# Will this change to a Trainium2 kernel pass its check?

The kernel runs 3 model parts in a row (loftr, wavlm, wan) on the 8 cores of one Trainium2 chip. It is written with Tile and Bass and kept as a source tree under src/, which a build step joins into one file. The check builds it, runs it in the instruction-level simulator with the race detector on, and compares the outputs with a reference. The source before the change passes.

## The change

~~~diff
--- a/src/schedule.py
+++ b/src/schedule.py
@@ -34,9 +34,10 @@
         wan_loads.mem_rows(s, n, ins)
         wan_loads.cross_columns(s, n, ins)
         wan_loads.bias_rows(s.late, nc.sync, n, ins)
-        loftr_front.later_loads(s, l, ins, ("o",))
     wavlm.zeros(h, k, w)
     exchange.scatter(tc, (l["l_got"][:, :], l["l_send"][:, :]), pattern=exchange.ROWS)
+    with s.block(h, "stream_loftr_o", gate=l["l_got"]):
+        loftr_front.later_loads(s, l, ins, ("o", "mup"))
     loftr.queries(h, k, l)
     with h.section("small_wavlm", [s.late]):
         wavlm_loads.small_loads(h, s.late, nc.scalar, k, w, ins)
@@ -47,55 +48,55 @@
     with h.section("small_wan", [s.late]):
         wan_loads.vector_rows(h, s.late, nc.scalar, k["rows2"], ins)
     with s.block(h, "stream_wavlm", gate=l["l_pab"]):
-        loftr_front.later_loads(s, l, ins, ("mup", "mdown"))
+        loftr_front.later_loads(s, l, ins, ("mdown",))
         wavlm_loads.loads(s, w, ins, ("k", "v", "q"))
+        wan_loads.slot_columns(h, s, n, ins)
     loftr.closing(h, k, l, n)
     with s.block(h, "stream_wavlm_o"):
         wavlm_loads.loads(s, w, ins, ("o",))
-    exchange.quiet_gather(
-        tc, n["n_kv2g"][:, :, :, :, :].rearrange("p t a r c -> p (t a) r c"), flat(n["n_kvs2"], "p t a c -> p (t a) c"),
-        "R p j c -> S p j R c", l["l_pab"][:, :])
     wavlm.vector_table(h, k, w)
     wan.cond(h, k, n)
     wavlm.project(h, s, k, w, l["l_y"], l["l_y"][:, :, 0:NA])
     exchange.gather(tc, (flat(w["w_kg"]), flat3(w["w_ks"])), (w["w_vg"][:, :, :], w["w_vs"][:, :]))
     loftr.rows_out(h, k, l)
-    wan.cross_keys(h, k, n)
-    wan.keep_warm(h, k, 8)
+    wan.keep_warm(h, k, 14)
+    exchange.quiet_gather(
+        tc, n["n_kv2g"][:, :, :, :, :].rearrange("p t a r c -> p (t a) r c"), flat(n["n_kvs2"], "p t a c -> p (t a) c"),
+        "R p j c -> S p j R c", w["w_vg"][:, :, :])
     wavlm.attention(h, s, k, w, l["l_y"], l["l_y"][:, :, 0:NA])
     with s.block(h, "stream_mod", gate=w["w_vg"], small=s.late):
+        wavlm_loads.ffn_loads(s, w, ins)
         wan_loads.mod_columns(s, n, ins, 0)
         wan_loads.mod_columns(s, n, ins, 1)
-        wavlm_loads.ffn_loads(s, w, ins)
         wan_loads.late_small(h, s.late, nc.sync, n, ins)
     exchange.gather(tc, *((flat(w[f"w_xg{c}"]), flat3(w[f"w_nb{c}"])) for c in range(2)))
     wan.modulation(h, k, n)
+    wan.cross_keys(h, k, n)
     exchange.gather(tc, (n["n_modg"][:, :].rearrange("p (r c) -> p r c", r=8), n["n_msend"][:, :]), stream="mod")
     exchange.quiet_gather(tc, y0_all[:, :, :], l["l_ynat"][:, :], "R p f -> S R p f", w["w_xg1"][:, :, :, :])
     with s.block(h, "stream_slots", gate=w["w_xg1"]):
-        wan_loads.slot_columns(h, s, n, ins)
-        wan_loads.square(s, n, ins, "cq", range(0, 1))
+        wan_loads.square(s, n, ins, "cq", range(0, 3))
     wavlm.feed_forward(h, k, w)
     exchange.scatter(tc, *((flat(w[f"w_parts{c}"]), flat(w[f"w_part{c}"])) for c in range(2)))
     wan.spread(h, k, n)
     wan.fold(h, n, range(0, 6))
     wan.keep_warm(h, k, 8)
     with s.block(h, "stream_o", gate=w["w_parts1"]):
-        wan_loads.square(s, n, ins, "cq", range(1, 3))
+        wan_loads.square(s, n, ins, "o", range(0, 2))
     wavlm.finish(h, k, w)
     wan.input_norm(h, k, n, w)
     exchange.gather(tc, (flat(n["n_ng"]), flat3(n["n_wn"])))
     wan.rope_tables(h, k, n)
     with s.block(h, "stream_cq", gate=n["n_ng"]):
         wan_loads.square(s, n, ins, "cq", range(3, 4))
-        wan_loads.square(s, n, ins, "o", range(0, 1))
+        wan_loads.square(s, n, ins, "o", range(2, 3))
     wan.keep_warm(h, k, 8)
     wan.queries_keys(h, k, n)
     exchange.gather(tc, (n["n_sg"][:, :], n["n_srow"][:, :]), pattern="R p f -> S (R p) f")
     wan.values_rope(h, k, n)
     wan.keep_warm(h, k, 6, bank=5)
     with s.block(h, "stream_co", gate=n["n_sg"]):
-        wan_loads.square(s, n, ins, "o", range(1, 4))
+        wan_loads.square(s, n, ins, "o", range(3, 4))
         wan_loads.square(s, n, ins, "co", range(0, 2))
     wan.self_attention(h, k, n)
     exchange.scatter(tc, (flat(n["n_recv"]), flat(n["n_send"])))
--- a/src/wan/selfatt.py
+++ b/src/wan/selfatt.py
@@ -40,43 +40,56 @@
         if u >= 3:
             act.wait(pe, turned[u - 3])
         exps.append(softmax.row_exp(h, h.bank[u][:, :], p[:, u % 3, :], neg[:, u : u + 1], tot[:, u : u + 1], scale=t["n_rq"][:, u : u + 1]))
-    def turn(u):
+    def divided(u):
         dve.wait(act, exps[u])
         dve.then(nc.vector.reciprocal(tot[:, u : u + 1], tot[:, u : u + 1]))
-        ready = dve.up(nc.vector.tensor_scalar(p[:, u % 3, :], p[:, u % 3, :], tot[:, u : u + 1], None, ALU.mult))
-        pe.wait(dve, ready)
+        ready.append(dve.up(nc.vector.tensor_scalar(p[:, u % 3, :], p[:, u % 3, :], tot[:, u : u + 1], None, ALU.mult)))
+    def turn(u):
+        pe.wait(dve, ready[u])
         if u >= 2:
-            pe.wait(*moved[u - 2])
+            pe.wait(act, moved[u - 2])
         view = h.bank[6 + u % 2][:, 0:256].bitcast(BF16)
         for rt in range(4):
             ins = nc.tensor.transpose(view[:, rt * 128 : rt * 128 + 128], p[:, u % 3, rt * 128 : rt * 128 + 128], k["ident"][:, :])
         turned[u] = pe.up(ins)
-        lane, copy = (act, nc.scalar.copy) if u % 2 else (dve, nc.vector.tensor_copy)
-        lane.wait(pe, turned[u])
-        moved[u] = (lane, lane.up(copy(t["n_pT"][:, :, u * 128 : u * 128 + 128], view.rearrange("p (r t) -> p r t", r=4))))
+    def move(u):
+        act.wait(pe, turned[u])
+        view = h.bank[6 + u % 2][:, 0:256].bitcast(BF16)
+        moved[u] = act.up(nc.scalar.copy(t["n_pT"][:, :, u * 128 : u * 128 + 128], view.rearrange("p (r t) -> p r t", r=4)))
+    ready = []
     maximum(0)
     maximum(1)
+    divided(0)
     turn(0)
     maximum(2)
+    divided(1)
     turn(1)
+    move(0)
     maximum(3)
+    divided(2)
+    move(1)
     turn(2)
     maximum(4)
+    divided(3)
+    move(2)
     turn(3)
     maximum(5)
-    for u in (2, 3):
-        pe.wait(*moved[u])
+    divided(4)
+    move(3)
+    turn(4)
+    pe.wait(act, moved[3])
     for rt in range(4):
         ins = nc.tensor.matmul(h.bank[0][:, :], lhsT=t["n_v"][:, rt, 0:128], rhs=t["n_pT"][:, rt, 0:512], start=rt == 0, stop=rt == 3)
     mixed = pe.up(ins)
-    turn(4)
+    divided(5)
+    move(4)
     turn(5)
+    move(5)
     act.wait(pe, mixed)
     send = t["n_send"]
     act.up(nc.scalar.activation(
         send[:, :, 0, :], h.bank[0][:, :].rearrange("p (s t) -> p s t", s=8), ACT.Identity, bias=t["n_bslot"][:, VA : VA + 1]))
-    for u in (4, 5):
-        pe.wait(*moved[u])
+    pe.wait(act, moved[5])
     for rt in range(4):
         ins = nc.tensor.matmul(h.bank[1][:, 0:256], lhsT=t["n_v"][:, rt, 128:256], rhs=t["n_pT"][:, rt, 512:768], start=rt == 0, stop=rt == 3)
     dve.wait(pe, pe.up(ins))
~~~

## Review

The diff adds a stream block, moves loads between blocks, moves a gather and changes its gate in schedule.py, and rewrites the turn order in src/wan/selfatt.py. This look reads lines 1 to 80 of the schedule: which order do the blocks, the gathers and the tile users have before the change?

~~~text
$ cat -n src/schedule.py | sed -n '1,80p'
1	from src.common import consts, exchange
2	from src.common.arena import Arena, BF16
3	from src.common.lanes import Hands, Lane
4	from src.common.stream import Stream
5	from src.loftr import front as loftr_front
6	from src.loftr import layer as loftr
7	from src.loftr import plan as loftr_plan
8	from src.loftr.config import NA, NB
9	from src.wan import layer as wan
10	from src.wan import loads as wan_loads
11	from src.wan import plan as wan_plan
12	from src.wavlm import layer as wavlm
13	from src.wavlm import plan as wavlm_plan
14	from src.wavlm import qkv as wavlm_loads
15	def flat(t, pattern="p a b c -> p a (b c)"):
16	    return t[:, :, :, :].rearrange(pattern)
17	def flat3(t):
18	    return t[:, :, :].rearrange("p a b -> p (a b)")
19	def run(tc, ins, outs):
20	    nc = tc.nc
21	    arena = Arena(nc)
22	    h = Hands(tc)
23	    s = Stream(tc)
24	    s.small, s.rows, s.late, s.v = (Lane(tc, None, n) for n in ("small", "rows", "late", "v"))
25	    k = arena.plan(consts.ROWS)
26	    l, w, n = arena.plan(loftr_plan.ROWS), arena.plan(wavlm_plan.ROWS), arena.plan(wan_plan.ROWS)
27	    ins = {name: v[:] for name, v in ins.items()}
28	    ins["table"] = nc.inline_tensor(consts.table_data(), name="table_in")[:, :]
29	    ins["percore"] = nc.inline_tensor(consts.per_core_data().reshape(8 * 128, consts.PER_CORE), name="percore_in")[:, :]
30	    y0_all = nc.dram_tensor("y0_all", [8, 80, 768], BF16)
31	    y1_all = nc.dram_tensor("y1_all", [8, 64, 768], BF16)
32	    loftr.opening(h, s, k, l, ins)
33	    with s.block(h, "stream_loftr", small=s.late):
34	        wan_loads.mem_rows(s, n, ins)
35	        wan_loads.cross_columns(s, n, ins)
36	        wan_loads.bias_rows(s.late, nc.sync, n, ins)
37	        loftr_front.later_loads(s, l, ins, ("o",))
38	    wavlm.zeros(h, k, w)
39	    exchange.scatter(tc, (l["l_got"][:, :], l["l_send"][:, :]), pattern=exchange.ROWS)
40	    loftr.queries(h, k, l)
41	    with h.section("small_wavlm", [s.late]):
42	        wavlm_loads.small_loads(h, s.late, nc.scalar, k, w, ins)
43	    loftr.prefix(h, k, l)
44	    exchange.scatter(tc, (l["l_pab"][:, :], l["l_pre"][:, :]), pattern=exchange.ROWS)
45	    loftr.inside(h, k, l)
46	    wan.mem_columns(h, k, n)
47	    with h.section("small_wan", [s.late]):
48	        wan_loads.vector_rows(h, s.late, nc.scalar, k["rows2"], ins)
49	    with s.block(h, "stream_wavlm", gate=l["l_pab"]):
50	        loftr_front.later_loads(s, l, ins, ("mup", "mdown"))
51	        wavlm_loads.loads(s, w, ins, ("k", "v", "q"))
52	    loftr.closing(h, k, l, n)
53	    with s.block(h, "stream_wavlm_o"):
54	        wavlm_loads.loads(s, w, ins, ("o",))
55	    exchange.quiet_gather(
56	        tc, n["n_kv2g"][:, :, :, :, :].rearrange("p t a r c -> p (t a) r c"), flat(n["n_kvs2"], "p t a c -> p (t a) c"),
57	        "R p j c -> S p j R c", l["l_pab"][:, :])
58	    wavlm.vector_table(h, k, w)
59	    wan.cond(h, k, n)
60	    wavlm.project(h, s, k, w, l["l_y"], l["l_y"][:, :, 0:NA])
61	    exchange.gather(tc, (flat(w["w_kg"]), flat3(w["w_ks"])), (w["w_vg"][:, :, :], w["w_vs"][:, :]))
62	    loftr.rows_out(h, k, l)
63	    wan.cross_keys(h, k, n)
64	    wan.keep_warm(h, k, 8)
65	    wavlm.attention(h, s, k, w, l["l_y"], l["l_y"][:, :, 0:NA])
66	    with s.block(h, "stream_mod", gate=w["w_vg"], small=s.late):
67	        wan_loads.mod_columns(s, n, ins, 0)
68	        wan_loads.mod_columns(s, n, ins, 1)
69	        wavlm_loads.ffn_loads(s, w, ins)
70	        wan_loads.late_small(h, s.late, nc.sync, n, ins)
71	    exchange.gather(tc, *((flat(w[f"w_xg{c}"]), flat3(w[f"w_nb{c}"])) for c in range(2)))
72	    wan.modulation(h, k, n)
73	    exchange.gather(tc, (n["n_modg"][:, :].rearrange("p (r c) -> p r c", r=8), n["n_msend"][:, :]), stream="mod")
74	    exchange.quiet_gather(tc, y0_all[:, :, :], l["l_ynat"][:, :], "R p f -> S R p f", w["w_xg1"][:, :, :, :])
75	    with s.block(h, "stream_slots", gate=w["w_xg1"]):
76	        wan_loads.slot_columns(h, s, n, ins)
77	        wan_loads.square(s, n, ins, "cq", range(0, 1))
78	    wavlm.feed_forward(h, k, w)
79	    exchange.scatter(tc, *((flat(w[f"w_parts{c}"]), flat(w[f"w_part{c}"])) for c in range(2)))
80	    wan.spread(h, k, n)
~~~

The schedule shows the order: slot_columns moves from the block stream_slots (line 76) up to stream_wavlm, cq and o slots move earlier, and n_kv2g is gathered later. Where does src/wan/plan.py, imported at line 11, place the tiles these loads fill?

~~~text
$ cat -n src/wan/plan.py | sed -n '1,80p'
1	from src.common.arena import BF16, F32
2	ROWS = [
3	    ("n_wmod", [128, 12, 1152], BF16, "W1", 36864),
4	    *((f"n_wo{q}", [128, 3, 1536], BF16, "W1", 9216 * q) for q in range(4)),
5	    *((f"n_wcq{q}", [128, 3, 1536], BF16, "W1", 36864 + 9216 * q) for q in range(4)),
6	    *((f"n_wco{q}", [128, 3, 1536], BF16, "W2", 9216 * q) for q in range(4)),
7	    ("n_wup", [128, 12, 560], BF16, "W1", 0),
8	    ("n_wdown", [112, 5, 1536], BF16, "W1", 13440),
9	    *((f"n_hg{c}", [128, 8, 3, 64], BF16, "W1", 36864 + 3072 * c) for c in range(4)),
10	    *((f"n_part{c}", [128, 8, 3, 64], BF16, "W1", 49152 + 3072 * c) for c in range(4)),
11	    *((f"n_parts{c}", [128, 8, 3, 64], BF16, "W1", 61440 + 3072 * c) for c in range(4)),
12	    ("n_raw", [128, 12, 3, 256], BF16, "W1", 0),
13	    ("n_wckv", [128, 12, 384], BF16, "WM", 18432),
14	    ("n_wf", [128, 6, 6, 128], BF16, "WF", 0),
15	    ("n_mem", [128, 2, 1536], BF16, "W2", 36864),
16	    ("n_memT", [128, 12, 256], BF16, "W2", 27648),
17	    ("n_junk", [128, 1536], BF16, "W1", 66048),
18	    ("n_junk32", [128, 2, 3, 128], F32, "W2", 30720),
19	    ("n_kvs2", [128, 2, 2, 192], BF16, "AC", 31232),
20	    ("n_kv2g", [128, 2, 2, 8, 192], BF16, "WM", 0),
21	    ("n_k2T", [128, 12, 256], BF16, "WM", 12288),
22	    ("n_modg", [128, 72], F32, "CK", 15456),
23	    ("n_mods", [128, 72], F32, "CK", 15744),
24	    ("n_sc", [128, 12], BF16, "CK", 16032),
25	    ("n_mod0", [128, 12], BF16, "CK", 16064),
26	    ("n_bslot", [128, 8], F32, "CK", 16096),
27	    ("n_btmp", [128, 6], F32, "CK", 16320),
28	    ("n_msend", [128, 9], F32, "CK", 16160),
29	    ("n_gg", [128, 12], F32, "CK", 16224),
30	    ("n_r2", [128, 2], F32, "CK", 16288),
31	    ("n_bias", [12, 4, 128], BF16, "CK", 7264),
32	    ("n_bckv", [1, 384], BF16, "CK", 5152),
33	    ("n_wn", [128, 6, 64], BF16, "AC", 29888),
34	    ("n_ng", [128, 8, 6, 64], BF16, "W2", 18432),
35	    ("n_csn", [128, 12, 64], BF16, "W1", 64512),
36	    ("n_dup", [128, 12, 128], BF16, "W2", 24576),
37	    ("n_cs", [128, 2, 768], BF16, "WM", 24576),
38	    ("n_kq", [128, 1792], BF16, "AC", 0),
39	    ("n_rot", [128, 1792], BF16, "AC", 3584),
40	    ("n_sqr", [128, 2, 512], BF16, "AC", 7168),
41	    ("n_t1", [128, 2, 512], BF16, "AC", 9216),
42	    ("n_t2", [128, 2, 512], BF16, "AC", 33472),
43	    ("n_rk", [128, 512], F32, "AC", 11264),
44	    ("n_p", [128, 3, 512], BF16, "AC", 13312),
45	    ("n_v", [128, 4, 256], BF16, "AC", 16384),
46	    ("n_pT", [128, 4, 768], BF16, "WM", 18432),
47	    ("n_srow", [1, 1024], BF16, "AC", 25280),
48	    ("n_sg", [8, 1024], BF16, "AC", 31424),
49	    ("n_neg", [128, 6], F32, "AC", 23296),
50	    ("n_tot", [128, 6], F32, "AC", 23328),
51	    ("n_rq", [128, 6], F32, "AC", 23360),
52	    ("n_send", [128, 8, 2, 64], BF16, "AC", 18432),
53	    ("n_recv", [128, 8, 2, 64], BF16, "AC", 20480),
54	    ("n_mixB", [128, 4, 64], BF16, "AC", 22784),
55	    ("n_x2", [128, 12, 64], F32, "W2", 36864),
56	    ("n_x2b", [128, 12, 64], BF16, "W2", 39936),
57	    ("n_x3", [128, 12, 64], F32, "W2", 41472),
58	    ("n_x3b", [128, 12, 64], BF16, "W2", 44544),
59	    ("n_q2p", [128, 6, 4, 64], BF16, "AC", 0),
60	    ("n_p2", [128, 6, 256], BF16, "AC", 3072),
61	    ("n_pT2", [128, 12, 128], BF16, "AC", 6144),
62	    ("n_cmix", [128, 12, 64], BF16, "AC", 9216),
63	    ("n_c", [128, 12, 64], F32, "AC", 10752),
64	    ("n_sq", [128, 12, 64], BF16, "AC", 13824),
65	    ("n_n", [128, 12, 64], BF16, "AC", 15360),
66	    *((f"n_h3{c}", [128, 3, 64], BF16, "AC", 16896 + 384 * c) for c in range(4)),
67	    ("n_rs", [128, 64], F32, "AC", 22528),
68	    ("n_hid", [112, 5, 512], BF16, "WM", 18432),
69	    ("n_y", [128, 12, 64], BF16, "AC", 0),
70	    ("n_ynat", [128, 768], BF16, "AC", 3072),
71	    ("n_yall", [128, 8, 768], BF16, "WM", 0),
72	]
~~~

The plan puts n_wo0 to n_wo3 at W1 0 to 36864, the n_wcq tiles at W1 from 36864, n_kv2g at WM 0, n_kvs2 at AC 31232 and n_bslot at CK 16096. Which tiles of wavlm_plan, imported in schedule.py line 13, lie in W1, WM, AC and CK over those bytes?

~~~text
$ cat -n src/wavlm/plan.py | sed -n '1,80p'
1	from src.common.arena import BF16, F32
2	ROWS = [
3	    ("w_wk", [128, 6, 768], BF16, "W2", 0),
4	    ("w_wv", [128, 6, 768], BF16, "W2", 9216),
5	    ("w_wq", [128, 6, 768], BF16, "W2", 18432),
6	    ("w_wo", [128, 6, 768], BF16, "W2", 27648),
7	    ("w_wup", [128, 6, 384], BF16, "W2", 36864),
8	    ("w_wdown", [128, 3, 768], BF16, "W2", 41472),
9	    ("w_bias", [6, 5, 128], BF16, "CK", 10336),
10	    ("w_bv", [1, 768], BF16, "CK", 11616),
11	    ("w_mixT", [128, 6, 64], BF16, "CK", 13152),
12	    ("w_vs", [64, 768], BF16, "CK", 13920),
13	    ("w_pos", [128, 6, 256], BF16, "WF", 0),
14	    ("w_qbd", [128, 6, 2, 64], BF16, "WF", 3072),
15	    ("w_vn", [128, 2, 768], BF16, "WF", 4608),
16	    ("w_vg", [64, 8, 768], BF16, "AC", 0),
17	    ("w_kg", [128, 8, 6, 64], BF16, "AC", 12288),
18	    ("w_ks", [128, 6, 64], BF16, "AC", 18432),
19	    ("w_neg", [128, 6], F32, "AC", 19200),
20	    ("w_sum", [128, 6], F32, "AC", 19232),
21	    ("w_x1", [128, 6, 64], F32, "AC", 19456),
22	    ("w_x1b", [128, 6, 64], BF16, "AC", 20992),
23	    ("w_rs", [128, 64], F32, "AC", 21760),
24	    ("w_sq", [128, 6, 64], BF16, "AC", 22016),
25	    ("w_p", [128, 6, 256], BF16, "AC", 25280),
26	    ("w_pT", [128, 12, 128], BF16, "AC", 28352),
27	    ("w_c", [128, 6, 64], F32, "AC", 31424),
28	    ("w_n", [128, 6, 64], F32, "AC", 32960),
29	    *((f"w_nb{c}", [128, 3, 64], BF16, "AC", 34496 + 384 * c) for c in range(2)),
30	    ("w_hid", [128, 3, 512], BF16, "AC", 35264),
31	    *((f"w_xg{c}", [128, 8, 3, 64], BF16, "W2", 3072 * c) for c in range(2)),
32	    *((f"w_part{c}", [128, 8, 3, 64], BF16, "W2", 6144 + 3072 * c) for c in range(2)),
33	    *((f"w_parts{c}", [128, 8, 3, 64], BF16, "W2", 12288 + 3072 * c) for c in range(2)),
34	    ("w_x2", [128, 6, 64], F32, "AC", 25280),
35	    ("w_x2b", [128, 6, 64], BF16, "AC", 26816),
36	    ("w_y", [128, 6, 64], BF16, "AC", 27584),
37	    ("w_ynat", [64, 768], BF16, "AC", 28352),
38	]
~~~

The plan of src/wan/plan.py gives the WAN side of the regions; this look, from the import in schedule.py line 7, asks where loftr_plan, whose tiles l_y, l_ynat, l_pab and l_got appear in the diff, places its tiles and the weights named o, mup and mdown.

~~~text
$ cat -n src/loftr/plan.py | sed -n '1,80p'
1	from src.common.arena import BF16, F32
2	ROWS = [
3	    ("l_wk", [128, 6, 768], BF16, "W1", 0),
4	    ("l_wv", [128, 6, 768], BF16, "W1", 9216),
5	    ("l_wq", [128, 6, 768], BF16, "W1", 18432),
6	    ("l_wo", [128, 6, 768], BF16, "W1", 27648),
7	    ("l_wup", [128, 6, 1536], BF16, "W1", 36864),
8	    ("l_wdown", [128, 12, 768], BF16, "W1", 55296),
9	    ("l_bias", [12, 5, 128], BF16, "CK", 7264),
10	    ("l_bv", [1, 768], BF16, "CK", 8544),
11	    ("l_vrows", [128, 128], BF16, "CK", 10080),
12	    ("l_xrow", [80, 768], BF16, "AC", 1856),
13	    ("l_xT", [128, 6, 80], BF16, "AC", 3392),
14	    ("l_c", [128, 6, 80], F32, "AC", 4352),
15	    ("l_sq", [128, 6, 80], BF16, "AC", 6272),
16	    ("l_rs", [128, 80], F32, "AC", 7232),
17	    ("l_n", [128, 6, 80], BF16, "AC", 7552),
18	    ("l_h", [128, 6, 80], BF16, "AC", 8512),
19	    ("l_kT", [128, 6, 80], BF16, "AC", 9472),
20	    ("l_e1", [128, 480], F32, "AC", 10432),
21	    ("l_e2", [128, 480], F32, "AC", 12352),
22	    ("l_qa", [128, 12, 128], BF16, "WM", 0),
23	    ("l_qb", [128, 12, 128], BF16, "WM", 3072),
24	    ("l_v1", [80, 12, 65], BF16, "AC", 16192),
25	    ("l_knat", [80, 768], BF16, "AC", 17760),
26	    ("l_send", [128, 780], BF16, "AC", 19296),
27	    ("l_got", [128, 780], BF16, "AC", 26496),
28	    ("l_pre", [128, 780], BF16, "AC", 28064),
29	    ("l_pab", [128, 780], BF16, "AC", 29632),
30	    ("l_sm", [80, 12, 128], BF16, "WM", 6144),
31	    ("l_x1", [128, 6, 80], F32, "AC", 36864),
32	    ("l_mix", [80, 768], BF16, "AC", 10432),
33	    ("l_mixT", [128, 6, 80], BF16, "AC", 12352),
34	    ("l_x1b", [128, 6, 80], BF16, "AC", 17760),
35	    ("l_hid", [128, 12, 80], BF16, "AC", 20864),
36	    ("l_y", [128, 6, 80], BF16, "AC", 22784),
37	    ("l_ynat", [80, 768], BF16, "AC", 23744),
38	]
~~~

The three plans show w_c at AC 31424, w_pT at AC 28352 and l_pab at AC 29632 near n_kvs2 at AC 31232, and w_parts1 at W2 15360 below n_ng. In which files are Stream, Lane, the arena and exchange?

~~~text
$ grep -rnE 'def |^class ' src/common
src/common/warm.py:1:def warm(h, k, bank, count):
src/common/warm.py:6:def filler(h, k, bank):
src/common/warm.py:7:    def fill(count):
src/common/arena.py:4:def region_starts():
src/common/arena.py:11:class Arena:
src/common/arena.py:12:    def __init__(self, nc):
src/common/arena.py:17:    def place(self, name, shape, dtype, region, offset=0):
src/common/arena.py:25:    def plan(self, rows):
src/common/stream.py:4:class Stream:
src/common/stream.py:5:    def __init__(self, tc):
src/common/stream.py:11:    def block(self, h, name, gate=None, small=None):
src/common/stream.py:18:    def load(self, dst, src, holds, engine=None):
src/common/stream.py:27:    def halves(self, key, dst, w, parts=2):
src/common/stream.py:33:def weight_view(w):
src/common/lanes.py:3:class Lane:
src/common/lanes.py:4:    def __init__(self, tc, engine, name):
src/common/lanes.py:6:    def up(self, ins, by=1):
src/common/lanes.py:10:    def then(self, ins):
src/common/lanes.py:13:    def wait(self, lane, count):
src/common/lanes.py:16:    def holds(self, *tensors, at=None):
src/common/lanes.py:18:class Hands:
src/common/lanes.py:19:    def __init__(self, tc):
src/common/lanes.py:29:    def me(self, engine):
src/common/lanes.py:34:    def table(self, name):
src/common/lanes.py:37:    def section(self, name, extra=()):
src/common/consts.py:26:def table_data():
src/common/consts.py:44:def per_core_data():
src/common/consts.py:49:def first(h, k):
src/common/consts.py:52:def selectors(h, k):
src/common/consts.py:54:    def pick(name, n):
src/common/consts.py:59:def rest(h, k):
src/common/vectors.py:3:def load_rows(lane, engine, rows, vectors):
src/common/vectors.py:7:def turn(h, cols, rows, first, count, identity, bank):
src/common/ffn.py:4:def up(h, *, x, w, bias, hid, tiles, rows, banks):
src/common/ffn.py:20:def down(h, *, hid, w, part, tiles, rows, banks, have, reuse):
src/common/ffn.py:42:def fold(h, k, *, parts, bias, banks):
src/common/matmul.py:3:def bias_cols(nc, out, bias, pick, tiles, n, first=0):
src/common/matmul.py:8:def weight_cols(nc, bank, w, x, ks, tiles, n, first=0, wait=None, last=True):
src/common/matmul.py:23:def transposes(nc, outs, ins, identity):
src/common/matmul.py:28:def token_rows(nc, banks, x, w, bias, ones, kt, n, width, wait=None):
(55 lines in all)
~~~

The same printed lines of the schedule use Stream from src/common/stream.py at line 4. What do s.block, its gate argument and its small argument make wait, and in which queue do the loads go?

~~~text
$ cat -n src/common/stream.py | sed -n '1,70p'
1	from contextlib import contextmanager
2	from src.common.lanes import Lane
3	RING = 12
4	class Stream:
5	    def __init__(self, tc):
6	        self.tc = tc
7	        self.ring = [Lane(tc, tc.nc.sync, f"ring{i}") for i in range(RING)]
8	        self.turn = 0
9	        self.at = {}
10	    @contextmanager
11	    def block(self, h, name, gate=None, small=None):
12	        with h.section(name, [*self.ring, *([small] if small else [])]):
13	            if gate is not None:
14	                sp = self.tc.nc.sync
15	                h.sp.up(sp.keepalive_nop([sp.lower_ap(gate[:])]))
16	                h.sp.holds(gate)
17	            yield
18	    def load(self, dst, src, holds, engine=None):
19	        lane = self.ring[self.turn % RING]
20	        self.turn += 1
21	        engine = engine or self.tc.nc.sync
22	        if lane.n:
23	            engine.wait_ge(lane.sem, lane.n)
24	        lane.up(engine.dma_start(out=dst, in_=src), 16)
25	        lane.holds(holds, at=lane.n)
26	        return lane, lane.n
27	    def halves(self, key, dst, w, parts=2):
28	        src = weight_view(w)
29	        kt = src.shape[1]
30	        for i in range(parts):
31	            rows = slice(i * kt // parts, (i + 1) * kt // parts)
32	            self.at[(*key, i)] = self.load(dst[:, rows, :], src[:, rows, :], dst)
33	def weight_view(w):
34	    return w.rearrange("(k p) n -> p k n", p=128)
~~~

stream.py lines 12 to 26 show that a block opens a section and that its gate is read by a nop on nc.sync, and that load itself issues a wait for the earlier count of its ring lane, if there is one in the section. What do Lane.holds and Hands.section tell Tile?

~~~text
$ cat -n src/common/lanes.py | sed -n '1,65p'
1	from contextlib import contextmanager
2	LN_EXP, GELU = "natural_log_exp_and_others", "gelu_apprx_tanh_and_others"
3	class Lane:
4	    def __init__(self, tc, engine, name):
5	        self.e, self.sem, self.n, self.held = engine, tc.alloc_semaphore(name), 0, []
6	    def up(self, ins, by=1):
7	        ins.then_inc(self.sem, by)
8	        self.n += by
9	        return self.n
10	    def then(self, ins):
11	        self.wait(self, self.up(ins))
12	        return self.n
13	    def wait(self, lane, count):
14	        if count:
15	            self.e.wait_ge(lane.sem, count)
16	    def holds(self, *tensors, at=None):
17	        self.held.append((at, [t[:] for t in tensors]))
18	class Hands:
19	    def __init__(self, tc):
20	        self.tc, self.nc = tc, tc.nc
21	        nc = tc.nc
22	        self.pe, self.act, self.dve, self.pool = (
23	            Lane(tc, e, n) for e, n in ((nc.tensor, "pe"), (nc.scalar, "act"), (nc.vector, "dve"), (nc.gpsimd, "pool"))
24	        )
25	        self.sp = Lane(tc, nc.sync, "sp")
26	        self.lanes = [self.pe, self.act, self.dve, self.pool, self.sp]
27	        self._me = {}
28	        self.bank = [nc.alloc_psum_tensor(f"bank{i}", [128, 512]) for i in range(8)]
29	    def me(self, engine):
30	        key = str(engine.engine)
31	        if key not in self._me:
32	            self._me[key] = engine.partition_id()
33	        return self._me[key]
34	    def table(self, name):
35	        self.nc.scalar.preload_act_table_set(name)
36	    @contextmanager
37	    def section(self, name, extra=()):
38	        done = {}
39	        lanes = [*self.lanes, *extra]
40	        for lane in lanes:
41	            lane.n, lane.held = 0, []
42	        with self.tc.tile_critical(name=name, done=done):
43	            yield
44	            for lane in lanes:
45	                assert lane.n or not lane.held, f"{name}: {lane.sem} holds tensors but never counts"
46	                if lane.n:
47	                    done[(lane.sem, lane.n)] = []
48	                for at, tensors in lane.held:
49	                    done.setdefault((lane.sem, at or lane.n), []).extend(tensors)
~~~

The grep over src/common named src/wan/plan.py's placer as arena.py, and the diff moves exchange.quiet_gather. This look opens src/wan/loads.py, whose functions the schedule calls: which tiles do slot_columns, mod_columns and square write?

~~~text
$ cat -n src/wan/loads.py | sed -n '1,80p'
1	from concourse import bass
2	from src.common.stream import weight_view
3	from src.wan.config import B_MOD, B_SLOT, B_UP, COND, G_CK, G_CQ, G_SLOT
4	def slots(me):
5	    return (me // 2) * 3 + (me % 2) * 2, (me // 2) * 3 + 1
6	def vector_rows(h, lane, engine, rows, ins):
7	    lane.holds(rows)
8	    def up(dst, src):
9	        lane.up(engine.dma_start(out=dst, in_=src), 16)
10	    def lines(name):
11	        return ins["wan_" + name].rearrange("(n p) -> n p", p=128)
12	    up(rows[COND : COND + 12, :], ins["wan_cond"].rearrange("o (n p) -> (o n) p", p=128))
13	    up(rows[B_MOD : B_MOD + 9, :], lines("b_mod"))
14	    heads = slots(h.me(engine))
15	    for i, name in enumerate(("b_q", "b_k", "b_v")):
16	        for j in range(2):
17	            up(rows[B_SLOT + 2 * i + j : B_SLOT + 2 * i + j + 1, :], lines(name)[bass.ds(heads[j], 1), :])
18	    for i, name in enumerate(("g_qn", "g_kn")):
19	        for j in range(2):
20	            up(rows[G_SLOT + 2 * i + j : G_SLOT + 2 * i + j + 1, :], lines(name)[bass.ds(heads[j], 1), :])
21	    up(rows[G_CQ : G_CQ + 12, :], lines("g_cqn"))
22	    up(rows[G_CK : G_CK + 12, :], lines("g_ckn"))
23	    up(rows[B_UP : B_UP + 5, 0:112], ins["wan_b_up"].rearrange("(n p) -> n p", p=112))
24	def mem_rows(s, t, ins):
25	    s.halves(("n", "mem"), t["n_mem"], ins["wan_mem"], parts=1)
26	def cross_columns(s, t, ins):
27	    for i, name in enumerate(("w_ck", "w_cv")):
28	        s.load(t["n_wckv"][:, :, i * 192 : i * 192 + 192], weight_view(ins["wan_" + name]), t["n_wckv"])
29	def mod_columns(s, t, ins, part):
30	    src = weight_view(ins["wan_w_mod"])
31	    rows = slice(6 * part, 6 * part + 6)
32	    s.load(t["n_wmod"][:, rows, :], src[:, rows, :], t["n_wmod"])
33	def slot_columns(h, s, t, ins):
34	    me = h.me(h.nc.sync)
35	    first = (me // 2) * 3 + me % 2
36	    for i, name in enumerate(("w_q", "w_k", "w_v")):
37	        s.load(t["n_raw"][:, :, i, :], weight_view(ins["wan_" + name])[:, :, bass.ds(first * 128, 256)], t["n_raw"])
38	def square(s, t, ins, name, parts):
39	    src = weight_view(ins["wan_w_" + name])
40	    for q in parts:
41	        s.load(t[f"n_w{name}{q}"][:, :, :], src[:, 3 * q : 3 * q + 3, :], t[f"n_w{name}{q}"])
42	def feed_forward(s, t, ins):
43	    s.load(t["n_wup"][:, :, :], weight_view(ins["wan_w_up"]), t["n_wup"])
44	    s.load(t["n_wdown"][:, :, :], ins["wan_w_down"].rearrange("(k p) n -> p k n", p=112), t["n_wdown"])
45	def bias_rows(lane, engine, t, ins):
46	    for i, name in enumerate(("b_ck", "b_cv")):
47	        lane.up(engine.dma_start(out=t["n_bckv"][0:1, i * 192 : i * 192 + 192], in_=ins["wan_" + name].unsqueeze(0)), 16)
48	    lane.holds(t["n_bckv"])
49	def late_small(h, lane, engine, t, ins):
50	    for i, name in enumerate(("b_o", "b_cq", "b_co", "b_down")):
51	        lane.up(engine.dma_start(out=t["n_bias"][:, i, :], in_=ins["wan_" + name].rearrange("(n p) -> n p", p=128)), 16)
52	    half = h.me(engine) % 2
53	    for i, name in enumerate(("cos", "sin")):
54	        src = ins["wan_" + name].rearrange("(a p) d -> p a d", p=128)
55	        lane.up(engine.dma_start(out=t["n_csn"][:, i * 6 : i * 6 + 4, :], in_=src), 16)
56	        lane.up(engine.dma_start(out=t["n_csn"][:, i * 6 + 4 : i * 6 + 6, :], in_=src[:, bass.ds(half * 2, 2), :]), 16)
57	    lane.holds(t["n_bias"], t["n_csn"])
~~~

lanes.py lines 37 to 49 show each section handing Tile its held tensors; loads.py line 37 shows slot_columns filling n_raw, which lies at W1 0, over l_wk, l_wv and n_wo0. Hazards: n_raw over late readers, w_c or w_pT over n_kvs2, moved ring counts, stale s.at, selfatt waits. Who reads, writes or holds these names?

~~~text
$ grep -rnE 'n_kvs2|n_kv2g|n_raw|"w_c"|"w_pT"|"l_w(k|v)"|s\.at\b|"n_wmod"|"w_w(up|down)"|"n_mem"|w_parts|"n_pT"' src
src/wan/tokens.py:84:                v = t["n_kv2g"][:, rt, 1, :, :].rearrange("p r c -> p (r c)")
src/wan/layer.py:32:        h.pe.holds(t["n_kv2g"], k["ident"], *h.bank[0:3])
src/wan/layer.py:55:        h.act.holds(w["w_c"], w["w_sq"], w["w_rs"], h.bank[7])
src/wan/layer.py:56:        h.dve.holds(w["w_y"], w["w_c"], w["w_rs"], t["n_wn"], *h.bank[6:8])
src/wan/close.py:9:        banks=(h.bank[6], h.bank[7]), c=w["w_c"][:, :, :], sq=w["w_sq"][:, :, :], rs=w["w_rs"][:, :],
src/wan/crosskv.py:14:                src = t["n_mem"][:, tt, (b * 4 + i) * 128 : (b * 4 + i) * 128 + 128]
src/wan/crosskv.py:36:        lane.holds(t["n_kvs2"], at=lane.up(copy(t["n_kvs2"][:, tt, :, :], bank[:, 0:384].rearrange("p (a c) -> p a c", a=2))))
src/wan/crosskv.py:43:        src = t["n_kv2g"][:, tt, 0, :, :].rearrange("p r c -> p (r c)")
src/wan/crosskv.py:48:        src = t["n_kv2g"][:, tt, 0, :, :].rearrange("p r c -> p (r c)")
src/wan/crosskv.py:59:                src = t["n_kv2g"][:, tt, 0, :, :].rearrange("p r c -> p (r c)")[:, head * 128 : head * 128 + 128]
src/wan/plan.py:3:    ("n_wmod", [128, 12, 1152], BF16, "W1", 36864),
src/wan/plan.py:12:    ("n_raw", [128, 12, 3, 256], BF16, "W1", 0),
src/wan/plan.py:15:    ("n_mem", [128, 2, 1536], BF16, "W2", 36864),
src/wan/plan.py:19:    ("n_kvs2", [128, 2, 2, 192], BF16, "AC", 31232),
src/wan/plan.py:20:    ("n_kv2g", [128, 2, 2, 8, 192], BF16, "WM", 0),
src/wan/plan.py:46:    ("n_pT", [128, 4, 768], BF16, "WM", 18432),
src/wan/mod.py:17:                bank[:, n : n + 1], lhsT=t["n_wmod"][:, kk, n * 128 : n * 128 + 128], rhs=t["n_sc"][:, kk : kk + 1],
src/wan/mod.py:36:                bank[:, i : i + 1], lhsT=t["n_raw"][:, kk, i // 2, (i % 2) * 128 : (i % 2) * 128 + 128],
src/wan/mod.py:59:            low = t["n_raw"][:, 6 + kk, :, bass.ds(at[0], 128)]
src/wan/mod.py:60:            top = t["n_raw"][:, kk, :, bass.ds(at[1], 128)]
src/wan/loads.py:25:    s.halves(("n", "mem"), t["n_mem"], ins["wan_mem"], parts=1)
src/wan/loads.py:32:    s.load(t["n_wmod"][:, rows, :], src[:, rows, :], t["n_wmod"])
src/wan/loads.py:37:        s.load(t["n_raw"][:, :, i, :], weight_view(ins["wan_" + name])[:, :, bass.ds(first * 128, 256)], t["n_raw"])
src/wan/selfatt.py:56:        moved[u] = (lane, lane.up(copy(t["n_pT"][:, :, u * 128 : u * 128 + 128], view.rearrange("p (r t) -> p r t", r=4))))
src/wan/selfatt.py:70:        ins = nc.tensor.matmul(h.bank[0][:, :], lhsT=t["n_v"][:, rt, 0:128], rhs=t["n_pT"][:, rt, 0:512], start=rt == 0, stop=rt == 3)
src/wan/selfatt.py:81:        ins = nc.tensor.matmul(h.bank[1][:, 0:256], lhsT=t["n_v"][:, rt, 128:256], rhs=t["n_pT"][:, rt, 512:768], start=rt == 0, stop=rt == 3)
src/wavlm/layer.py:38:        have = ffn.up(h, x=x, w=t["w_wup"], bias=bias, hid=t["w_hid"], tiles=FF_TILES, rows=128, banks=h.bank)
src/wavlm/layer.py:40:        ffn.down(h, hid=t["w_hid"], w=t["w_wdown"], part=_names(t, "part0", "part1"), tiles=FF_TILES, rows=128, banks=h.bank, have=have, reuse=FF_TILES)
src/wavlm/close.py:10:        banks=(h.bank[6], h.bank[7]), c=t["w_c"][:, :, :], sq=t["w_sq"][:, :, :], rs=t["w_rs"][:, :],
src/wavlm/close.py:11:        out=t["w_c"][:, :, :], kt=KT, n=N, eps=EPS, fill=filler(h, k, h.bank[2]),
src/wavlm/close.py:13:    return norms.gain_and_bias(h, x=t["w_c"], out=t[out], gain=k["vecs2"][:, gain : gain + KT], bias=k["vecs2"][:, bias : bias + KT], kt=KT)
src/wavlm/close.py:33:    (done,) = ffn.fold(h, k, parts=[t["w_parts0"], t["w_parts1"]], bias=t["w_bias"][:, 4, :], banks=[bank])
src/wavlm/plan.py:7:    ("w_wup", [128, 6, 384], BF16, "W2", 36864),
src/wavlm/plan.py:8:    ("w_wdown", [128, 3, 768], BF16, "W2", 41472),
src/wavlm/plan.py:26:    ("w_pT", [128, 12, 128], BF16, "AC", 28352),
src/wavlm/plan.py:27:    ("w_c", [128, 6, 64], F32, "AC", 31424),
src/wavlm/plan.py:33:    *((f"w_parts{c}", [128, 8, 3, 64], BF16, "W2", 12288 + 3072 * c) for c in range(2)),
src/wavlm/attend.py:20:        h, k, score=score, banks=h.bank[0:3], p=t["w_p"], pT=t["w_pT"], neg=t["w_neg"], total=t["w_sum"], turn_banks=h.bank[3:5],
src/wavlm/attend.py:31:                    rhs=t["w_pT"][:, pair * 2 + rt, :], start=rt == 0, stop=rt == 1,
src/schedule.py:56:        tc, n["n_kv2g"][:, :, :, :, :].rearrange("p t a r c -> p (t a) r c"), flat(n["n_kvs2"], "p t a c -> p (t a) c"),
(53 lines in all)
~~~

lanes.py showed that tensors go to Tile with a semaphore count; the grep over src/common listed no exchange functions before its cut. How does exchange.quiet_gather, moved in the diff and given w_vg as last argument, order its reads, its writes and its gate?

~~~text
$ cat -n src/common/exchange.py | sed -n '1,70p'
1	ALL = [list(range(8))]
2	GATHER, SCATTER, ROWS = "R p f -> S p R f", "R p S f -> S p R f", "R (S p) f -> S (R p) f"
3	def _sends(tc, pairs, stream=None, **how):
4	    with tc.collective(replica_groups=ALL, shared_outs=[dst for dst, _ in pairs], sems=len(pairs), stream=stream) as cc:
5	        incs = [cc.remote_dma_broadcast_einops(dst, src, remote_sem=got, **how) for got, (dst, src) in zip(cc.sems, pairs)]
6	        for got, inc, (dst, _) in zip(cc.sems, incs, pairs):
7	            cc.wait_inc(got, inc, acquire=[dst])
8	def gather(tc, *pairs, pattern=GATHER, stream=None):
9	    _sends(tc, pairs, stream=stream, repeat=pattern)
10	def scatter(tc, *pairs, pattern=SCATTER):
11	    _sends(tc, pairs, rearrange=pattern)
12	def quiet_gather(tc, dst, src, pattern, after):
13	    pool = tc.nc.gpsimd
14	    gate = pool.keepalive_nop([pool.lower_ap(after)])
15	    with tc.issue_after(gate.ins):
16	        _sends(tc, [(dst, src)], stream="quiet", repeat=pattern)
~~~

exchange.py lines 3 to 16 show quiet_gather placing a gate nop on gpsimd and its send under issue_after of that nop, in the stream named quiet, with a semaphore from the collective and wait_inc acquiring dst. cross_keys, its reader, now follows the w_xg gather. How do the libraries assign semaphores?

~~~text
$ grep -rnE 'shared_outs|def collective|def issue_after|cc\.sems|def wait_inc|peer.*(free|ready|reuse|release)|stream=' docs
(library or docs, not printed)
~~~

The grep did not show how semaphores are assigned; it pointed to docs/trainium-docs/programming-models/02-tile.md line 87, which names tc.collective(shared_outs=...). Do the lines around it say how a collective orders remote writes, waits, source reuse and critical sections?

~~~text
$ cat -n docs/trainium-docs/programming-models/02-tile.md | sed -n '64,140p'
(library or docs, not printed)
~~~

02-tile.md lines 116 to 135 describe the default entry waits of a critical section and say that done= removes the entry wait and the exit drain. What was read leaves open the full order that done= sections give, and how arrival semaphores are assigned in a stream.

## Verdict

1. The change moves loads and the n_kv2g gather in src/schedule.py and the transposes and copies in src/wan/selfatt.py.
2. Self attention: turn(u) still waits for moved[u - 2], and every move now lies on ACT. In the printed order move(2) precedes turn(4) and move(3) precedes turn(5). The first product waits for moved[3], which counts after moves 0 to 2, and the second for moved[5]. Each row_exp for u >= 3 still waits for turned[u - 3]. These hunk lines close the n_p and n_pT hazards, with no cycle seen. The start of the body of maximum was not read.
3. n_raw (W1 0 to 18432, wan plan line 12) now fills over l_wk and l_wv. Its readers in mod.py lines 36, 59 and 60 precede the o loads over W1 0 to 18432 by schedule order. Release likely follows from holds; those lines stay unread.
4. The cq loads 0 to 2 cover W1 36864 to 64512, exactly n_wmod; they stand after modulation.
5. n_kvs2 (AC 31232 to 32768) now lives until w_vg arrives. w_pT ends at 31424 and w_c starts there, so their writers likely wait for the send. The gate needs w_vg, not attention, so no cycle appears.
6. The heaviest risk is the late reader of n_kv2g in cross_keys together with the second send in the quiet stream. shared_outs and wait_inc with acquire likely cover it; semaphore assignment stays open.
7. No hazard read fires.

Forecast: passes.

## The check

~~~text
tile_stack_loftr_wavlm_wan.py: 37 modules, 1904 lines
Relative error of output 0 in the simulator: 3.018e-03
Relative error of output 1 in the simulator: 8.437e-03
Relative error of output 2 in the simulator: 8.072e-03
1 passed
~~~

## What the pass rests on

The check passed with relative errors of at most 8.437e-03, and its output does not show what orders the done= sections. The candidate from the diff is the wait of turn(u) for moved[u - 2], since every copy now runs on ACT, moves 0 to 4 after the row_exp of a later tile. Do the lines of maximum and turn give PE another order behind those copies?

~~~text
$ cat -n src/wan/selfatt.py | sed -n '18,97p'
18	    act.wait(pe, cols)
19	    rq = norms.rsqrt(h, t["n_rq"][:, :], h.bank[7][:, 0:6], 1.0 / D, EPS, factor=math.log(SCALE))
20	    dve.wait(act, rk)
21	    for i in range(2):
22	        x = t["n_rot"][:, i * 512 : i * 512 + 512]
23	        ins = nc.vector.tensor_tensor(x, x, t["n_rk"][:, :], ALU.mult)
24	    return dve.up(ins), rq
25	def attention(h, k, t, keys, rq):
26	    nc, pe, act, dve = h.nc, h.pe, h.act, h.dve
27	    rot, p, neg, tot = t["n_rot"], t["n_p"], t["n_neg"], t["n_tot"]
28	    pe.wait(dve, keys)
29	    scored, exps, turned, moved = [], [], {}, {}
30	    for u in range(6):
31	        q = 1024 + u * 128
32	        kcol = 0 if u < 4 else 512
33	        scored.append(pe.up(nc.tensor.matmul(h.bank[u][:, :], lhsT=rot[:, q : q + 128], rhs=rot[:, kcol : kcol + 512], start=True, stop=True)))
34	    dve.wait(act, rq)
35	    def maximum(u):
36	        dve.wait(pe, scored[u])
37	        dve.then(nc.vector.tensor_reduce(neg[:, u : u + 1], h.bank[u][:, :], mybir.AxisListType.X, ALU.max, negate=True))
38	        top = dve.up(nc.vector.tensor_tensor(neg[:, u : u + 1], neg[:, u : u + 1], t["n_rq"][:, u : u + 1], ALU.mult))
39	        act.wait(dve, top)
40	        if u >= 3:
41	            act.wait(pe, turned[u - 3])
42	        exps.append(softmax.row_exp(h, h.bank[u][:, :], p[:, u % 3, :], neg[:, u : u + 1], tot[:, u : u + 1], scale=t["n_rq"][:, u : u + 1]))
43	    def divided(u):
44	        dve.wait(act, exps[u])
45	        dve.then(nc.vector.reciprocal(tot[:, u : u + 1], tot[:, u : u + 1]))
46	        ready.append(dve.up(nc.vector.tensor_scalar(p[:, u % 3, :], p[:, u % 3, :], tot[:, u : u + 1], None, ALU.mult)))
47	    def turn(u):
48	        pe.wait(dve, ready[u])
49	        if u >= 2:
50	            pe.wait(act, moved[u - 2])
51	        view = h.bank[6 + u % 2][:, 0:256].bitcast(BF16)
52	        for rt in range(4):
53	            ins = nc.tensor.transpose(view[:, rt * 128 : rt * 128 + 128], p[:, u % 3, rt * 128 : rt * 128 + 128], k["ident"][:, :])
54	        turned[u] = pe.up(ins)
55	    def move(u):
56	        act.wait(pe, turned[u])
57	        view = h.bank[6 + u % 2][:, 0:256].bitcast(BF16)
58	        moved[u] = act.up(nc.scalar.copy(t["n_pT"][:, :, u * 128 : u * 128 + 128], view.rearrange("p (r t) -> p r t", r=4)))
59	    ready = []
60	    maximum(0)
61	    maximum(1)
62	    divided(0)
63	    turn(0)
64	    maximum(2)
65	    divided(1)
66	    turn(1)
67	    move(0)
68	    maximum(3)
69	    divided(2)
70	    move(1)
71	    turn(2)
72	    maximum(4)
73	    divided(3)
74	    move(2)
75	    turn(3)
76	    maximum(5)
77	    divided(4)
78	    move(3)
79	    turn(4)
80	    pe.wait(act, moved[3])
81	    for rt in range(4):
82	        ins = nc.tensor.matmul(h.bank[0][:, :], lhsT=t["n_v"][:, rt, 0:128], rhs=t["n_pT"][:, rt, 0:512], start=rt == 0, stop=rt == 3)
83	    mixed = pe.up(ins)
84	    divided(5)
85	    move(4)
86	    turn(5)
87	    move(5)
88	    act.wait(pe, mixed)
89	    send = t["n_send"]
90	    act.up(nc.scalar.activation(
91	        send[:, :, 0, :], h.bank[0][:, :].rearrange("p (s t) -> p s t", s=8), ACT.Identity, bias=t["n_bslot"][:, VA : VA + 1]))
92	    pe.wait(act, moved[5])
93	    for rt in range(4):
94	        ins = nc.tensor.matmul(h.bank[1][:, 0:256], lhsT=t["n_v"][:, rt, 128:256], rhs=t["n_pT"][:, rt, 512:768], start=rt == 0, stop=rt == 3)
95	    dve.wait(pe, pe.up(ins))
96	    src = h.bank[1][:, 0:256].rearrange("p (s t) -> p s t", s=4)
97	    for i in range(2):
~~~

Lines 35 to 79 show no other order: turn(2) waits for ready[2], which follows exps[2] on ACT, while ACT starts move(0) after exps[2]. Only for turn(5) does line 80 also cover the bank. Does the check report PE transposing over bank 6 or 7 before the ACT copy has read it?

Lines 49 and 50 of src/wan/selfatt.py keep PE from transposing tile u into bank 6 + u % 2 before ACT has copied tile u - 2 out of it. Now that row_exp(u) precedes move(u - 2) on ACT, the wait for ready[u] proves only row_exp(u), so it does not cover that copy. Without the wait, turn(2) can write bank 6 while move(0) reads it, and likewise bank 7 for turn(3) and move(1), and bank 6 for turn(4) and move(2). The race detector should name a PSUM race between a PE transpose and an ACT copy.

~~~diff
--- a/src/wan/selfatt.py
+++ b/src/wan/selfatt.py
@@ -46,8 +46,6 @@
         ready.append(dve.up(nc.vector.tensor_scalar(p[:, u % 3, :], p[:, u % 3, :], tot[:, u : u + 1], None, ALU.mult)))
     def turn(u):
         pe.wait(dve, ready[u])
-        if u >= 2:
-            pe.wait(act, moved[u - 2])
         view = h.bank[6 + u % 2][:, 0:256].bitcast(BF16)
         for rt in range(4):
             ins = nc.tensor.transpose(view[:, rt * 128 : rt * 128 + 128], p[:, u % 3, rt * 128 : rt * 128 + 128], k["ident"][:, :])
~~~

A data race is likely: RaceCondition in the run on bank6 (or bank7) between the PE transpose of line 53 and the ACT copy of line 58; the build itself should succeed.

~~~text
tile_stack_loftr_wavlm_wan.py: 37 modules, 1902 lines
E   concourse.bass_interp.WorkerRaceCondition: Worker process crashed during simulation: 1 (exit code 1), 2 (exit code 1), 3 (exit code 1), 4 (exit code 1), 5 (exit code 1), 6 (exit code 1), 7 (exit code 1), 8 (exit code 1)
E   Worker 1 raised bass_rust.PsumBankConflict: PSUM bank conflict (core 0): PE WRITE(bank6) and the earlier Activation READ(bank6) both use PSUM bank 6, partitions 0-31, and nothing orders them: the earlier instruction is Activation instruction #136 and engine PE is only synchronized with Activation instructions through #135. Two engines may not access one 2048-byte PSUM bank within the same 32-partition quadrant at the same time, reads included and whether or not their bytes overlap (here partitions 0-127 on Activation and 0-127 on PE): the bank is one single-ported RAM per partition and the hardware does not arbitrate. On trn2 the NEFF runs to completion and NRT reports TRAINIUM_NC_ERROR_TYPE_PSUM_COLLISION (NRT_EXEC_COMPLETED_WITH_ERR, code 1004), a colliding read can return corrupted data and a colliding Activation or DVE write is mostly dropped; measured for every pairing of a PE write, an Activation read or write and a DVE read or write in one block, clean across quadrants and across banks. Order the two with a semaphore wait, or put them on different banks. (neuron-cc's sched
E   Prior Instruction I-2230 : ACT TensorCopy wait:S[pe]>=100 out=[dt.bfloat16@timed_kernel/n_pT_245_set:[[3072, 128], [768, 4], [1, 128]]] in=[dt.bfloat16@bank6_set:[[1024, 128], [1, 512]]]  update:S[act]++1 layer=timed_kernel
E   Current Instruction I-2245 :  PE Matmult wait:S[dve]>=117 out=[dt.bfloat16@bank6_set:[[1024, 128], [1, 128]]] in=[dt.bfloat16@timed_kernel/ident_94_set:[[128, 128], [1, 128]], dt.bfloat16@timed_kernel/n_p_243_set+1024:[[1536, 128], [1, 128]]] start_tensor_calc=True stop_tensor_calc=True is_transpose=True tile_size=(128, 128) tile_position=(0, 0)  layer=timed_kernel
E   Prior READ AP: PhysicalAccessPattern(ap=[[1024, 128], [1, 512]], offset=0, dtype=dt.bfloat16, dynamic_ap_info=None, memref='bank6', memsetref='bank6_set', shape_register=None, bass_ap=None)
E   Current WRITE AP: PhysicalAccessPattern(ap=[[1024, 128], [1, 128]], offset=0, dtype=dt.bfloat16, dynamic_ap_info=None, memref='bank6', memsetref='bank6_set', shape_register=None, bass_ap=None)
E   Prior Instruction Traceback:
E     File "test_sim_stack_loftr_wavlm_wan.py", line 1161, in test_tile_stack_loftr_wavlm_wan
E       _rtest()
E     File "test_sim_stack_loftr_wavlm_wan.py", line 867, in test_tile_stack_loftr_wavlm_wan
E       _ret = tile_stack_loftr_wavlm_wan_kernel(tc, ins, outs)
E     File "src/main.py:19, in tile_stack_loftr_wavlm_wan_kernel
E       schedule__run(tc, ins, outs)
E     File "src/schedule.py:101, in schedule__run
E       wan_layer__self_attention(h, k, n)
E     File "src/wan/layer.py:78, in wan_layer__self_attention
E       wan_selfatt__attention(h, k, t, keys, rq)
E     File "src/wan/selfatt.py:65, in wan_selfatt__attention
E       move(0)
E     File "src/wan/selfatt.py:56, in move
E       moved[u] = act.up(nc.scalar.copy(t["n_pT"][:, :, u * 128 : u * 128 + 128], view.rearrange("p (r t) -> p r t", r=4)))
E   Current Instruction Traceback:
E     File "test_sim_stack_loftr_wavlm_wan.py", line 1161, in test_tile_stack_loftr_wavlm_wan
E       _rtest()
E     File "test_sim_stack_loftr_wavlm_wan.py", line 867, in test_tile_stack_loftr_wavlm_wan
E       _ret = tile_stack_loftr_wavlm_wan_kernel(tc, ins, outs)
E     File "src/main.py:19, in tile_stack_loftr_wavlm_wan_kernel
E       schedule__run(tc, ins, outs)
E     File "src/schedule.py:101, in schedule__run
E       wan_layer__self_attention(h, k, n)
E     File "src/wan/layer.py:78, in wan_layer__self_attention
E       wan_selfatt__attention(h, k, t, keys, rq)
E     File "src/wan/selfatt.py:69, in wan_selfatt__attention
E       turn(2)
E     File "src/wan/selfatt.py:51, in turn
E       ins = nc.tensor.transpose(view[:, rt * 128 : rt * 128 + 128], p[:, u % 3, rt * 128 : rt * 128 + 128], k["ident"][:, :])
E   (The other workers' errors are in this exception's `raised`, and on stderr.)
1 failed
~~~

## Why

In src/wan/selfatt.py, turn(u) and turn(u - 2) transpose into the same PSUM bank, 6 + u % 2. In the changed kernel ACT issues exps[2] before move(0), so PE's wait for ready[2] does not cover that copy; the wait for moved[0] does. With the waits for moved[u - 2] removed, worker 1 reported PE's write of bank6 in turn(2) as unordered with ACT's read in move(0). The runs do not isolate why the moved loads and the later n_kv2g gather in src/schedule.py pass.

Before the change and in the version that passed, PE waited for the copy of tile u - 2 before transposing tile u, from u = 2 on, into its bank; in the changed kernel without that wait, bank6 conflicted.

Read before the verdict: src/schedule.py:1-80, src/wan/plan.py:1-80, src/wavlm/plan.py:1-80, src/loftr/plan.py:1-80, src/common/stream.py:1-70, src/common/lanes.py:1-65, src/wan/loads.py:1-80, src/common/exchange.py:1-70, docs/trainium-docs/programming-models/02-tile.md:64-140.
